# Will this change to a Trainium2 kernel pass its check?

The kernel runs 3 model parts in a row (loftr, citri, dsdec) on the 8 cores of one Trainium2 chip. It is written with Tile and Bass and kept as a source tree under src/, which a build step joins into one file. The check builds it, runs it in the instruction-level simulator with the race detector on, and compares the outputs with a reference. The source before the change passes.

## The change

~~~diff
--- a/src/citri/down.py
+++ b/src/citri/down.py
@@ -10,8 +10,9 @@
     k.nc.gpsimd.memset(a.pat[:, 0:6], 1.0).then_inc(k.pool, 1)
     k.nc.gpsimd.memset(a.pat[:, 6:7], 128.0).then_inc(k.pool, 1)
     k.nc.gpsimd.memset(a.pat[:, 7:14], 0.0).then_inc(k.pool, 1)
-    k.nc.sync.dma_start(out=a.brow[0:1, 0:2, :].rearrange("o i c -> o (i c)"), in_=k.ins["citri_b_down0"].rearrange("(o c) -> o c", o=1)).then_inc(k.small.bdown, 16)
     return n._replace(pool=n.pool + 3)
+def bias(k):
+    k.nc.sync.dma_start(out=k.a.brow[0:1, 0:2, :].rearrange("o i c -> o (i c)"), in_=k.ins["citri_b_down0"].rearrange("(o c) -> o c", o=1)).then_inc(k.small.bdown, 16)
 def rows(k, n, act):
     nc, a = k.nc, k.a
     out = [a.f32(BANK)[:, o * W:o * W + W] for o in range(8)]
--- a/src/citri/norm.py
+++ b/src/citri/norm.py
@@ -1,7 +1,7 @@
 from src.citri import conv
 from src.citri.config import ORDER, VEC
 from src.common import consts, norms
-def run(k, n, pe):
+def run(k, n, pe, wait, filled):
     nc, a = k.nc, k.a
     for i, (engine, copy, sem) in enumerate(((nc.scalar, nc.scalar.copy, k.act), (nc.vector, nc.vector.tensor_copy, k.dve), (nc.scalar, nc.scalar.copy, k.act))):
         engine.wait_ge(k.pe, pe - 2 + i)
@@ -12,10 +12,12 @@
     nc.tensor.wait_ge(k.act, n.act)
     nc.tensor.wait_ge(k.dve, n.dve)
     n = norms.mean(k, n, a.ones10[:], 2, 128, [a.ub[:, b, :] for b in range(8)], a.mu2[:])
-    consts.warm(k, 6, 24)
+    n = wait(n)
+    consts.warm(k, 6, 6)
     spans = (slice(0, 3), slice(3, 6), slice(6, 8))
     n = norms.center(k, n, [(src, a.c2[:, b, c], a.mu2[:, c], m) for i in range(3) for src, b, c, m in conv.parts(a, i)],
                      [(a.c2[:, s, :], a.c2q[:, s, :], 2 * i + 2) for i, s in enumerate(spans)])
+    n = filled(n)
     n = norms.deviation(k, n, a.ones10[:], 3, 128, [(a.c2q[:, b, :], n.act - 2 + b // 3) for b in range(8)], a.eps[:, 1:2], a.rs3[:])
     consts.warm(k, 6, 18)
     return norms.scale(k, n, a.c2, a.rs3[:], a.h3, 128, a.vc2, [VEC["g_a"] + b for b in ORDER])
--- a/src/citri/plan.py
+++ b/src/citri/plan.py
@@ -3,6 +3,6 @@
     "ones10 vc2 diag wup wdown wsq wex vr3 vc3 csb cs turn ub mu2 c2 c2q rs3 gb2 hid2 pat wq3 rot lat2 lat3 lat4 lat5 latT2 qs qpad whose "
 )
 PAIR = (
-    "ident brow pat y0o gb2 h3p psend vc2 wdown wsq ysb wuk wukT wkv lat3 lat4 lat5 latT3 latT4 latT5 "
+    "ident brow pat y0o gb2 h3p psend vc2 wdown wsq ysb wuk wukT wkv lat5 latT5 "
 )
 
--- a/src/common/arena.py
+++ b/src/common/arena.py
@@ -36,7 +36,7 @@
     ("x3f", [128, 8, 48], F32), ("x3", [128, 8, 48], BF), ("x3q", [128, 8, 48], BF), ("xg", [128, 16, 48], BF), ("r3", [128, 48], F32), ("r3c", [48, 1], F32),
     ("qn", [128, 2, 48], BF), ("qr", [64, 2, 48], BF), ("qs", [128, 8, 10, 6], BF), ("qall", [128, 8, 10, 6], BF), ("qpad", [128, 5, 6, 32], BF),
     ("kvs", [48, 72], BF), ("kvall", [6, 8, 72], BF), ("latn", [6, 576], BF), ("lsq", [6, 4], F32), ("krt", [64, 6], BF),
-    ("newT", [128, 5, 6], BF), ("P", [96, 2, 512], BF), ("smx", [96, 2, 8], F32), ("dg", [96, 2, 96], BF), ("PT", [128, 2, 4, 96], BF), ("pn", [96, 2, 6], BF), ("PTn", [6, 2, 96], BF), ("ctxT", [128, 4, 96], BF),
+    ("newT", [128, 5, 6], BF), ("P", [96, 2, 512], BF), ("smx", [96, 2, 8], F32), ("sown", [96, 2, 3], F32), ("snew", [96, 2], F32), ("dg", [96, 2, 96], BF), ("PT", [128, 2, 4, 96], BF), ("pn", [96, 2, 6], BF), ("PTn", [6, 2, 96], BF), ("ctxT", [128, 4, 96], BF),
     ("y2T", [128, 16, 48], BF), *((f"y2r{q}", [48, 512], BF) for q in range(4)), ("rotT", [64, 6, 512], BF),
 ]
 PSEND = [("psend", [128, 8, 128], BF)]
--- a/src/common/exchange.py
+++ b/src/common/exchange.py
@@ -6,7 +6,8 @@
             before()
         incs = [cc.remote_dma_broadcast_einops(dst, src, remote_sem=recv, **pattern) for (dst, src, pattern), recv in zip(moves, cc.sems)]
         for (dst, _, _), recv, inc in zip(moves, cc.sems, incs):
-            cc.wait_inc(recv, inc, acquire=[dst])
+            for _ in range(8):
+                cc.wait_inc(recv, inc // 8, acquire=[dst], block_collective=True)
         return cc.last_trigger
 GATHER = dict(repeat="R p f -> S p R f")
 def to_partner(k, ready, dst, src, there, credit=None):
--- a/src/common/softmax.py
+++ b/src/common/softmax.py
@@ -11,9 +11,8 @@
     nc.scalar.wait_ge(k.dve, dve)
     nc.scalar.activation(out=out, in_=src, func=AF.Exp, scale=scale, bias=stats[:, 1:2], accum_out=stats[:, 2:3]).then_inc(k.act, 1)
     return n._replace(act=n.act + 1)
-def late(k, n, src, stats, scale, pe, dve):
+def late(k, n, src, stats, scale, dve):
     nc = k.nc
-    nc.vector.wait_ge(k.pe, pe)
     nc.vector.wait_ge(k.dve, dve)
     nc.vector.tensor_scalar(stats[:, 3:4], src, stats[:, 0:1], -scale, OP.max, OP.mult).then_inc(k.dve, 1)
     nc.scalar.wait_ge(k.dve, n.dve + 1)
--- a/src/dsdec/cache.py
+++ b/src/dsdec/cache.py
@@ -17,13 +17,15 @@
             cols = [slice(128 * (2 * h + c), 128 * (2 * h + c) + 128) for c in range(2)]
             transposes.turn(k, pair[h], ((k.a.lat[first + i][:, j, cols[c]], c * 512 + j * 128) for c in range(2) for j in range(4))).then_inc(k.pe, 1)
     return n._replace(pe=n.pe + 2 * len(banks))
-def copied(k, n, first, banks, pe):
+def copied(k, n, first, banks, pe, alone=False):
     nc = k.nc
+    act, dve = (nc.scalar, nc.scalar.copy, k.act), (nc.vector, nc.vector.tensor_copy, k.dve)
     for i, (*pair, _, _) in enumerate(banks):
-        for h, (engine, copy, sem) in enumerate(((nc.scalar, nc.scalar.copy, k.act), (nc.vector, nc.vector.tensor_copy, k.dve))):
+        for h, (engine, copy, sem) in enumerate((dve if alone else act, dve)):
             engine.wait_ge(k.pe, pe + 2 * i + h + 1)
             copy(k.a.latT[first + i][:, 2 * h:2 * h + 2, :].rearrange("p c s -> p (c s)"), k.a.bf(pair[h])).then_inc(sem, 1)
-    return n._replace(act=n.act + len(banks), dve=n.dve + len(banks))
+    m = len(banks)
+    return n._replace(act=n.act + (0 if alone else m), dve=n.dve + (2 * m if alone else m))
 def latents(k, n, first, banks):
     banks = [(x, y, n.act + left, n.dve + left) for x, y, left in banks]
     return copied(k, turned(k, n, first, banks), first, banks, n.pe)
--- a/src/dsdec/latent.py
+++ b/src/dsdec/latent.py
@@ -18,9 +18,9 @@
     nc.vector.tensor_copy(a.krt[:], a.bf(0)[0:64, 24:30]).then_inc(k.dve, 1)
     nc.vector.tensor_copy(a.newT[:, 0:4, :], a.bf(0)[:, 0:24].rearrange("p (c b) -> p c b", c=4)).then_inc(k.dve, 1)
     return n._replace(pe=n.pe + 1, act=n.act + 3, dve=n.dve + 3)
-def rotary(k, n):
+def rotary(k, n, part):
     nc, a = k.nc, k.a
-    nc.tensor.wait_ge(k.dve, n.dve - 1)
+    nc.tensor.wait_ge(k.dve, part)
     nc.tensor.matmul(a.f32(1)[0:64, 0:6], a.turn[:], a.krt[:], start=True, stop=True).then_inc(k.pe, 1)
     nc.vector.wait_ge(k.pe, n.pe + 1)
     nc.vector.tensor_copy(a.newT[0:64, 4, :], a.f32(1)[0:64, 0:6]).then_inc(k.dve, 1)
--- a/src/dsdec/plan.py
+++ b/src/dsdec/plan.py
@@ -3,7 +3,7 @@
     "ident eps e2r sq sqb vc2 gl wex x3f x3 x3q xg vc3 r3 r3c ones10 wq3 wkv qn qr turn wukT rot rotT wuv0 wuv1 wuv2 wuv3 wgate wdown hid2 precv yT y0o y1T "
 )
 ATTEND = (
-    "ones5 ident eps qall qpad kvall latn lsq gc krt turn latT0 latT1 latT2 latT3 latT4 latT5 rotT newT P smx dg PT whose pn PTn lat0 lat1 lat2 lat3 lat4 lat5 ctxT wuv0 wuv1 wuv2 "
+    "ones5 ident eps qall qpad kvall latn lsq gc krt turn latT0 latT1 latT2 latT3 latT4 latT5 rotT newT P smx sown snew dg PT whose pn PTn lat0 lat1 lat2 lat3 lat4 lat5 ctxT wuv0 wuv1 wuv2 "
     "wuv3 wo3 wupg fall "
 )
 PROJECT = (
--- a/src/dsdec/scores.py
+++ b/src/dsdec/scores.py
@@ -1,3 +1,5 @@
+from src.common.gemm import product
+from src.common.ops import AX, OP
 BANKS, NEW = (4, 6), 5
 def pack(k, n):
     for h, (copy, sem) in enumerate(((k.nc.vector.tensor_copy, k.dve), (k.nc.scalar.copy, k.act))):
@@ -7,7 +9,7 @@
 def span(k, t):
     return k.a.f32(BANKS[t])[0:96, :]
 def new_span(k, t):
-    return k.a.f32(NEW)[0:96, t:t + 1]
+    return k.a.snew[:, t:t + 1]
 def past(k, n, t, parts):
     nc, a = k.nc, k.a
     for c in parts:
@@ -19,15 +21,18 @@
         ins.then_inc(k.pe, 1)
         n = n._replace(pe=n.pe + 1)
     return n
-def new(k, n):
+def new(k, n, keys):
     nc, a = k.nc, k.a
-    nc.tensor.wait_ge(k.dve, n.dve)
+    nc.tensor.wait_ge(k.dve, keys)
     for t in range(2):
-        for i in range(3):
-            b = 3 * t + i
-            for c in range(5):
-                p = 128 if c < 4 else 64
-                ins = nc.tensor.matmul(new_span(k, t)[32 * i:32 * i + 32], a.qpad[0:p, c, b, :], a.newT[0:p, c, b:b + 1], start=c == 0, stop=c == 4)
+        s = slice(3 * t, 3 * t + 3)
+        pieces = [(a.qpad[0:p, c, s, :].rearrange("p b r -> p (b r)"), a.newT[0:p, c, s]) for c, p in enumerate((128, 128, 128, 128, 64))]
+        ins = product(k, a.f32(NEW)[0:96, s], pieces)
     ins.then_inc(k.pe, 1)
-    return n._replace(pe=n.pe + 1)
+    nc.vector.wait_ge(k.pe, n.pe + 1)
+    own = a.whose[:, 0, 0:3].unsqueeze(1).broadcast_to([96, 2, 3])
+    nc.vector.tensor_tensor(a.sown[:], a.f32(NEW)[0:96, 0:6].rearrange("p (t i) -> p t i", t=2), own, OP.mult).then_inc(k.dve, 1)
+    nc.vector.wait_ge(k.dve, n.dve + 1)
+    nc.vector.tensor_reduce(a.snew[:], a.sown[:], AX.X, OP.add).then_inc(k.dve, 1)
+    return n._replace(pe=n.pe + 1, dve=n.dve + 2)
 
--- a/src/dsdec/weights.py
+++ b/src/dsdec/weights.py
@@ -5,8 +5,8 @@
     return softmax.maximum(k, n, span(k, t), k.a.smx[:, t, :], SCALE, pe)
 def powers(k, n, t, dve):
     return softmax.powers(k, n, span(k, t), k.a.P[:, t, :], k.a.smx[:, t, :], SCALE, dve)
-def late(k, n, t, pe, dve):
-    return softmax.late(k, n, new_span(k, t), k.a.smx[:, t, :], SCALE, pe, dve)
+def late(k, n, t, dve):
+    return softmax.late(k, n, new_span(k, t), k.a.smx[:, t, :], SCALE, dve)
 def factors(k, n, t, act):
     a = k.a
     return softmax.factors(k, n, a.smx[:, t, :], act, ((a.dg[:, t, :], a.ident[0:96, 0:96], 4), (a.pn[:, t, :], a.whose[:, t, :], 5)))
--- a/src/loftr/mlp.py
+++ b/src/loftr/mlp.py
@@ -3,7 +3,7 @@
 from src.loftr.config import NP, VEC
 from src.loftr.plan import WMDOWN, WMUP
 from src.common.gemm import block, product
-def norm(k, n):
+def norm(k, n, wait, filled):
     nc, a = k.nc, k.a
     half = [a.f32(5 + h)[:, 0:2 * NP].rearrange("p (b c) -> p b c", b=2) for h in range(2)]
     nc.vector.wait_ge(k.pe, n.pe - 1)
@@ -15,9 +15,10 @@
     nc.tensor.wait_ge(k.act, n.act)
     nc.tensor.wait_ge(k.dve, n.dve)
     n = norms.mean(k, n, a.ones5[:], 7, NP, [a.x1b[:, b, :] for b in range(4)], a.mu1[:])
-    consts.warm(k, 1, 16)
+    n = wait(n)
     n = norms.center(k, n, [(half[h], a.c1[:, 2 * h:2 * h + 2, :], a.mu1[:], 2) for h in range(2)],
                      [(a.c1[:, 2 * h:2 * h + 2, :], a.c1q[:, 2 * h:2 * h + 2, :], h + 1) for h in range(2)])
+    n = filled(n)
     n = norms.deviation(k, n, a.ones5[:], 0, NP, [(a.c1q[:, b, :], n.act - 1 + b // 2) for b in range(4)], a.eps[:, 0:1], a.rs2[:])
     consts.warm(k, 1, 16)
     return norms.scale(k, n, a.c1, a.rs2[:], a.h2, NP, a.vc1, [VEC["g_m"] + b for b in range(4)])
--- a/src/loftr/plan.py
+++ b/src/loftr/plan.py
@@ -4,6 +4,6 @@
     "gc csb lat0 lat1 latT0 latT1 "
 )
 DENSE = (
-    "ident e0 eps edge sall sn sd qT neg mixT x brow wo x1b ones5 mu1 c1 c1q rs2 h2 gb1 vc1 wmup hid1 wmdown y0c y0o "
+    "ident e0 eps edge latT3 latT4 sall sn sd qT neg mixT x brow wo x1b ones5 mu1 c1 c1q rs2 h2 gb1 vc1 wmup hid1 wmdown y0c y0o "
 )
 
--- a/src/schedule.py
+++ b/src/schedule.py
@@ -36,6 +36,12 @@
         n = state.blank(k, n)
         close(k, n, "state")
     return n
+def between(k, b, bank):
+    before = []
+    def wait(n):
+        before.append(n.pe)
+        return cache.turned(k, n, b, (bank,))
+    return wait, lambda n: cache.copied(k, n, b, (bank,), before[0], alone=True)
 def second(k, n):
     a = k.a
     with section(k, "dense", "0123", plan1.DENSE + plan2.DENSE, ("h3", 1, "h3 wuk", "4567"), ("y0r", 3, "y0r")):
@@ -53,17 +59,18 @@
         n = state.total(k, n)
         n = query.mix(k, n)
         n = o = oproj.run(k, n)
-        n = mlp.norm(k, n)
+        n = mlp.norm(k, n, *between(k, 3, (3, 4, 0, 0)))
         n = mlp.up(k, n)
         n = vectors.turn(k, n)
         n = mlp.down(k, n)
         stream.run(k, plan1.WMUP, load.weights(k, "w_mup", "w_mdown"))
         stream.run(k, plan2.WUP, load2.second(k, o.pe))
+        down.bias(k)
         n, ready = conv.edges(k, n)
         n = conv.run(k, n, ready, lambda n: out.copy(k, out.turn(k, n), n.pe + 1, k.mark.y0r))
         c = n.pe
         n = vectors.blank(k, n)
-        n = norm2.run(k, n, c)
+        n = norm2.run(k, n, c, *between(k, 4, (4, 5, 0, 0)))
         k.nc.vector.wait_ge(k.dve, n.dve)
         k.nc.vector.nop().then_inc(k.mark.h3, 1)
         n = u = up.run(k, n, True)
@@ -77,7 +84,7 @@
         load3.latent(k)
         n = vectors.pad(k, n, k.a.wgate)
         n = cache.keys(k, n, 4)
-        n = cache.latents(k, n, 3, ((6, 7, 0), (5, 4, 0), (6, 7, 1)))
+        n = cache.latents(k, n, 5, ((6, 7, 0),))
         before = n.act
         n = up.run(k, n, False, free, down.rows(k, n, before))
         n = n._replace(pe=n.pe + 1)
@@ -119,16 +126,16 @@
         n = u = scores.past(k, n, 0, range(5))
         n = latent.norm(k, n)
         n = scores.past(k, n, 1, range(2))
-        n = latent.rotary(k, n)
-        n = m = weights.maximum(k, n, 0, u.pe)
+        n = m = weights.maximum(k, n._replace(dve=n.dve), 0, u.pe)
+        n = r = latent.rotary(k, n, m.dve - 3)
+        n = e = weights.powers(k, n, 0, m.dve)
+        n = scores.new(k, n, r.dve)
         n = v = scores.past(k, n, 1, range(2, 5))
-        n = w = scores.new(k, n._replace(dve=m.dve - 2))._replace(dve=m.dve)
-        n = e = weights.powers(k, n, 0, m.dve)
-        n = q = weights.late(k, n, 0, w.pe, m.dve)
+        n = q = weights.late(k, n, 0, n.dve)
         n = x = weights.maximum(k, n, 1, v.pe)
         n = f = weights.factors(k, n, 0, q.act)
         n = weights.powers(k, n, 1, x.dve)
-        n = z = weights.late(k, n, 1, w.pe, x.dve)
+        n = z = weights.late(k, n, 1, x.dve)
         n = weights.turn(k, n, 0, f.dve)
         n = g = weights.factors(k, n, 1, z.act)
         n = weights.turn(k, n, 1, g.dve)
~~~

## Review

The change touches the exchange waits, the score path of dsdec, PSUM banks used during the norms, SBUF lifetimes and one bias load. Which sections, engine orders and semaphore counts does src/schedule.py set around these places?

~~~text
$ cat -n src/schedule.py | sed -n '1,80p'
1	from src.citri import conv, down, gate, pair, up
2	from src.citri import load as load2
3	from src.citri import norm as norm2
4	from src.citri import out as out2
5	from src.citri import plan as plan2
6	from src.common import consts, rows, stream
7	from src.common.kernel import START
8	from src.common.sections import close, section, solo
9	from src.dsdec import cache, context, final, latent, scores, vectors, weights
10	from src.dsdec import down as down3
11	from src.dsdec import load as load3
12	from src.dsdec import mlp as mlp3
13	from src.dsdec import oproj as oproj3
14	from src.dsdec import plan as plan3
15	from src.dsdec import query as query3
16	from src.loftr import kv, load, mlp, norm, oproj, out, query, state
17	from src.loftr import plan as plan1
18	def first(k):
19	    with section(k, "state", "01234567", plan1.STATE, ("state", 4, "ssend")):
20	        load.start(k)
21	        n = consts.fixed(k, START)
22	        k.nc.tensor.wait_ge(k.dve, 1)
23	        consts.warm(k, 3, 60)
24	        n, ready = norm.run(k, n)
25	        n = p = kv.project(k, n, ready)
26	        consts.warm(k, 5, 12)
27	        n = kv.counts(k, n)
28	        n = kv.activate(k, n, p.pe)
29	        n = kv.state(k, n, k.mark.state)
30	        n = query.project(k, n)
31	        n = cache.latents(k, n, 0, ((2, 3, 0), (6, 7, 0)))
32	        n = load2.taps(k, n)
33	        n = load2.columns(k, n)
34	        n = load.columns(k, n)
35	        n = consts.means(k, n)
36	        n = state.blank(k, n)
37	        close(k, n, "state")
38	    return n
39	def second(k, n):
40	    a = k.a
41	    with section(k, "dense", "0123", plan1.DENSE + plan2.DENSE, ("h3", 1, "h3 wuk", "4567"), ("y0r", 3, "y0r")):
42	        stream.behind(k, 1)
43	        n = vectors.columns(k, n)
44	        n = mlp.bias(k, n)
45	        n = norm2.bias(k, n)
46	        n = conv.diagonals(k, n, range(8))
47	        n = down.begin(k, n)
48	        stream.run(k, plan3.LAT[2], [load3.cache(k, 2)])
49	        stream.run(k, plan1.WO, load.weights(k, "w_o"))
50	        stream.run(k, plan3.LAT[3], [*(load3.cache(k, b) for b in range(3, 6)), load3.keys(k)])
51	        n = cache.latents(k, n, 2, ((1, 6, 0),))
52	        consts.warm(k, 5, 16)
53	        n = state.total(k, n)
54	        n = query.mix(k, n)
55	        n = o = oproj.run(k, n)
56	        n = mlp.norm(k, n)
57	        n = mlp.up(k, n)
58	        n = vectors.turn(k, n)
59	        n = mlp.down(k, n)
60	        stream.run(k, plan1.WMUP, load.weights(k, "w_mup", "w_mdown"))
61	        stream.run(k, plan2.WUP, load2.second(k, o.pe))
62	        n, ready = conv.edges(k, n)
63	        n = conv.run(k, n, ready, lambda n: out.copy(k, out.turn(k, n), n.pe + 1, k.mark.y0r))
64	        c = n.pe
65	        n = vectors.blank(k, n)
66	        n = norm2.run(k, n, c)
67	        k.nc.vector.wait_ge(k.dve, n.dve)
68	        k.nc.vector.nop().then_inc(k.mark.h3, 1)
69	        n = u = up.run(k, n, True)
70	        stream.run(k, plan3.WQ, load3.second(k, c))
71	        close(k, n, "dense")
72	    k.tc.no_sync_barrier()
73	    return n, [u.act - 3 + b for b in range(4)]
74	def half(k, n, free):
75	    with section(k, "pair", "0123", plan2.PAIR, ("gate", 3, "e2s hid2 wup wgate", "4567")):
76	        stream.behind(k, 2)
77	        load3.latent(k)
78	        n = vectors.pad(k, n, k.a.wgate)
79	        n = cache.keys(k, n, 4)
80	        n = cache.latents(k, n, 3, ((6, 7, 0), (5, 4, 0), (6, 7, 1)))
~~~

The lines show that the dense section declares its tiles in plan lists, and that lat3, lat4 and lat5 load at line 50 before the norms at 56 and 66 that would now transpose lat3 and lat4. What do the pair section and the attention section do after line 80, and in which order do the score steps stand?

~~~text
$ cat -n src/schedule.py | sed -n '80,159p'
80	        n = cache.latents(k, n, 3, ((6, 7, 0), (5, 4, 0), (6, 7, 1)))
81	        before = n.act
82	        n = up.run(k, n, False, free, down.rows(k, n, before))
83	        n = n._replace(pe=n.pe + 1)
84	        n = gate.sums(k, n, k.mark.gate)
85	        m, act = n, n.act
86	        n = down.partial(k, n, range(1), act)
87	        n = gate.squeeze(k, n, k.mark.gate)
88	        n = down.partial(k, n, range(1, 8), act)
89	        close(k, n, "pair")
90	    return n
91	def third(k, n):
92	    a = k.a
93	    with section(k, "gate", "01234567", plan3.GATE, ("kvs", 1, "kvs"), ("qs", 2, "qs"), ("y1r", 1, "y1r")):
94	        stream.behind(k, 3)
95	        stream.run(k, plan3.WUV, load3.third(k))
96	        n = down.own(k, n, range(6))
97	        n = gate.excite(k, n)
98	        n = w = down.own(k, n, range(6, 8))
99	        n = gate.forward(k, n)
100	        n = f = query3.norm(k, n)
101	        n = h = down.scaled(k, n, w.pe)
102	        n = query3.project(k, n, f, k.mark.kvs)
103	        n = query3.absorb(k, n, k.mark.qs)
104	        k.nc.tensor.wait_ge(k.mark.qs, 2)
105	        n = g = down.gated(k, n, h.act)
106	        n = cache.rotary(k, n, (1, 2, 3))
107	        n = out2.turn(k, n, g.dve, k.mark.y1r)
108	        close(k, n, "gate")
109	    return n
110	def fourth(k, n):
111	    with section(k, "attend", "0123456", plan3.ATTEND, ("mixs", 1, "mixs")):
112	        stream.behind(k, 4)
113	        stream.run(k, plan3.WO, load3.fourth(k))
114	        n = p = scores.pack(k, n)
115	        n = final.blank(k, n)
116	        n = vectors.pad(k, n, k.a.wupg)
117	        k.nc.tensor.wait_ge(k.act, p.act)
118	        k.nc.tensor.wait_ge(k.dve, p.dve)
119	        n = u = scores.past(k, n, 0, range(5))
120	        n = latent.norm(k, n)
121	        n = scores.past(k, n, 1, range(2))
122	        n = latent.rotary(k, n)
123	        n = m = weights.maximum(k, n, 0, u.pe)
124	        n = v = scores.past(k, n, 1, range(2, 5))
125	        n = w = scores.new(k, n._replace(dve=m.dve - 2))._replace(dve=m.dve)
126	        n = e = weights.powers(k, n, 0, m.dve)
127	        n = q = weights.late(k, n, 0, w.pe, m.dve)
128	        n = x = weights.maximum(k, n, 1, v.pe)
129	        n = f = weights.factors(k, n, 0, q.act)
130	        n = weights.powers(k, n, 1, x.dve)
131	        n = z = weights.late(k, n, 1, w.pe, x.dve)
132	        n = weights.turn(k, n, 0, f.dve)
133	        n = g = weights.factors(k, n, 1, z.act)
134	        n = weights.turn(k, n, 1, g.dve)
135	        n = context.context(k, n)
136	        n = context.mix(k, n, k.mark.mixs)
137	        consts.warm(k, 3, 24)
138	        close(k, n, "attend")
139	    return n
140	def run(k):
141	    a = k.a
142	    n = first(k)
143	    state.gather(k)
144	    stream.release(k)
145	    n, free = second(k, n)
146	    with solo(k, "rows0", k.y0[:, :], a.y0r[:]):
147	        rows.send(k, out.places(k, k.y0), k.far.y0, k.sent.y0)
148	        k.nc.gpsimd.nop().then_inc(k.mark.rows0, 1)
149	    k.tc.no_sync_barrier()
150	    pair.norm(k)
151	    stream.release(k)
152	    n = half(k, n, free)
153	    gate.gather(k)
154	    stream.release(k)
155	    pair.parts(k, n)
156	    got = []
157	    query3.scatter(k, lambda: got.append(third(k, n)))
158	    (n,) = got
159	    stream.release(k)
~~~

The section order of the first half is known, with the norms at lines 56 and 66 ahead of the pair section. Which lines of src/common/exchange.py hold the waits on the exchange?

~~~text
$ grep -rnE . src/common/exchange.py
1:from src.common.cores import CHIP_ARMS, engines, target
2:EVERY = [list(range(8))]
3:def broadcast(tc, *moves, before=None):
4:    with tc.collective(replica_groups=EVERY, shared_outs=[dst for dst, _, _ in moves], sems=len(moves)) as cc:
5:        if before:
6:            before()
7:        incs = [cc.remote_dma_broadcast_einops(dst, src, remote_sem=recv, **pattern) for (dst, src, pattern), recv in zip(moves, cc.sems)]
8:        for (dst, _, _), recv, inc in zip(moves, cc.sems, incs):
9:            cc.wait_inc(recv, inc, acquire=[dst])
10:        return cc.last_trigger
11:GATHER = dict(repeat="R p f -> S p R f")
12:def to_partner(k, ready, dst, src, there, credit=None):
13:    pool = k.nc.gpsimd
14:    for arm in pool.switch_core_id(n=CHIP_ARMS):
15:        other = target(arm, arm.logical % 8 ^ 1)
16:        assert engines(arm, arm.logical % 8 ^ 1) == 16
17:        for sem, value in ready:
18:            pool.wait_ge(sem, value)
19:        pool.remote_dma(dst, src, remote_sem=there, local_sem=k.sent.pair, **other)
20:        if credit:
21:            pool.remote_sem_update(remote_sem=credit, local_sem=k.sent.pair, **other)
~~~

The lines show one wait_inc per destination with the whole increment, while the change makes eight waits of an eighth each; the fourth section's order is lines 119 to 134. Where does the library define wait_inc, and which lines treat block_collective and waits that different increments can meet?

~~~text
$ grep -rnE 'def wait_inc|block_collective|different increments|ambiguous|def remote_dma_broadcast_einops' lib/concourse
(library or docs, not printed)
~~~

Line 9 of src/common/exchange.py is the wait that the change splits, and the library definition has not been read yet. Which lines of src/dsdec/latent.py set latent norm, rotary and newT, on which engines, for the reordered score path?

~~~text
$ grep -rnE . src/dsdec/latent.py
1:from src.common.ops import AF, OP
2:def norm(k, n):
3:    nc, a = k.nc, k.a
4:    kv = a.kvall[:].rearrange("b r c -> b (r c)")
5:    nc.scalar.activation(out=a.latn[:, 0:512], in_=kv[:, 0:512], func=AF.Square, accum_out=a.lsq[:, 0:1]).then_inc(k.act, 1)
6:    nc.scalar.wait_ge(k.act, n.act + 1)
7:    nc.scalar.activation(out=a.lsq[:, 1:2], in_=a.lsq[:, 0:1], func=AF.Ln, scale=1 / 512, bias=a.eps[0:6, 1:2]).then_inc(k.act, 1)
8:    nc.scalar.wait_ge(k.act, n.act + 2)
9:    nc.scalar.activation(out=a.lsq[:, 2:3], in_=a.lsq[:, 1:2], func=AF.Exp, scale=-0.5).then_inc(k.act, 1)
10:    nc.vector.wait_ge(k.act, n.act + 3)
11:    nc.vector.scalar_tensor_tensor(a.latn[:, 0:512], kv[:, 0:512], a.lsq[:, 2:3], a.gc[:], OP.mult, OP.mult).then_inc(k.dve, 1)
12:    nc.tensor.transpose(a.bf(0)[0:64, 24:30], kv[:, 512:576], a.ident[0:6, 0:6])
13:    nc.tensor.wait_ge(k.dve, n.dve + 1)
14:    for c in range(4):
15:        ins = nc.tensor.transpose(a.bf(0)[:, c * 6:c * 6 + 6], a.latn[:, c * 128:c * 128 + 128], a.ident[0:6, 0:6])
16:    ins.then_inc(k.pe, 1)
17:    nc.vector.wait_ge(k.pe, n.pe + 1)
18:    nc.vector.tensor_copy(a.krt[:], a.bf(0)[0:64, 24:30]).then_inc(k.dve, 1)
19:    nc.vector.tensor_copy(a.newT[:, 0:4, :], a.bf(0)[:, 0:24].rearrange("p (c b) -> p c b", c=4)).then_inc(k.dve, 1)
20:    return n._replace(pe=n.pe + 1, act=n.act + 3, dve=n.dve + 3)
21:def rotary(k, n):
22:    nc, a = k.nc, k.a
23:    nc.tensor.wait_ge(k.dve, n.dve - 1)
24:    nc.tensor.matmul(a.f32(1)[0:64, 0:6], a.turn[:], a.krt[:], start=True, stop=True).then_inc(k.pe, 1)
25:    nc.vector.wait_ge(k.pe, n.pe + 1)
26:    nc.vector.tensor_copy(a.newT[0:64, 4, :], a.f32(1)[0:64, 0:6]).then_inc(k.dve, 1)
27:    return n._replace(pe=n.pe + 1, dve=n.dve + 1)
~~~

The grep pointed to lib/concourse/tile.py lines 727 to 806. Open hazards: split exchange waits that another sender's increment may meet, latT3 and latT4 bytes in the dense section, the lat loads, the moved brow load, and newT readiness. What does a wait with block_collective count and hold?

~~~text
$ cat -n lib/concourse/tile.py | sed -n '727,806p'
(library or docs, not printed)
~~~

The latent lines show krt at count 2 and newT at count 3 of norm's three vector steps, and the rotary copy adding one more. Which PSUM banks do the conv lines fill, given that the change transposes into banks 4 and 5 before the centering?

~~~text
$ grep -rnE . src/citri/conv.py
1:from src.citri.config import CONV_N, FIRST, ORDER, OWN_IN, OWN_OUT, TAPS
2:from src.common.ops import OP, spread
3:from src.common.gemm import product
4:BANKS = (0, 1, 7)
5:def diagonals(k, n, blocks):
6:    for b in blocks:
7:        taps = k.a.vc2[:, 0:88].rearrange("p (j b) -> p j b", b=8)[:, :, b]
8:        k.nc.gpsimd.affine_select(out=k.a.diag[:, b], in_=spread(taps, 2, 128), compare_op=OP.is_equal, fill=0.0, base=0,
9:                                  pattern=[[0, TAPS], [-1, 128]], channel_multiplier=1).then_inc(k.pool, 1)
10:    return n._replace(pool=n.pool + len(blocks))
11:def edges(k, n):
12:    nc, a = k.nc, k.a
13:    early, late = (128, 5, 2), (122, 6, 3)
14:    for engine, sem, h, (first, m, e) in ((nc.gpsimd, k.pool, 0, early), (nc.gpsimd, k.pool, 0, late), (nc.vector, k.dve, 1, early), (nc.gpsimd, k.pool, 1, late)):
15:        cols = a.y0c[:, 2 * h:2 * h + 2, first:first + m]
16:        engine.wait_ge(*((k.act, n.act) if h else (k.dve, n.dve)))
17:        engine.tensor_scalar(cols, cols, a.edge[:, e:e + 1], None, OP.mult).then_inc(sem, 1)
18:    at = 0
19:    for first, m in OWN_IN:
20:        nc.gpsimd.tensor_copy(a.y0o[:, :, at:at + m], a.y0c[:, :, first:first + m]).then_inc(k.pool, 1)
21:        at += m
22:    ready = (((k.pool, n.pool + 2),), ((k.pool, n.pool + 3), (k.dve, n.dve + 1)))
23:    return n._replace(dve=n.dve + 1, pool=n.pool + 5), ready
24:def run(k, n, ready, half):
25:    nc, a = k.nc, k.a
26:    for s, b in enumerate(ORDER):
27:        for sem, value in ready[s // 4] if s % 4 == 0 else ():
28:            nc.tensor.wait_ge(sem, value)
29:        out = a.f32(BANKS[s // 3])[:, (s % 3) * CONV_N:(s % 3 + 1) * CONV_N]
30:        ins = product(k, out, ((a.diag[:, b, j, :], a.y0c[:, b % 4, FIRST + j:FIRST + j + CONV_N]) for j in range(TAPS)))
31:        if s in (2, 5, 7):
32:            ins.then_inc(k.pe, 1)
33:            n = n._replace(pe=n.pe + 1)
34:        if s == 4:
35:            n = half(n)
36:    return n
37:def parts(a, i):
38:    out, at, m = [], 0, (3, 3, 2)[i]
39:    bank = a.f32(BANKS[i])[:, 0:m * CONV_N].rearrange("p (b c) -> p b c", b=m)
40:    for first, n in OWN_OUT:
(43 lines in all)
~~~

The wait executes on Pool and the conv lines take banks 0, 1 and 7, so banks 4 and 5 are outside the conv sums; out.turn's bank is still open. Which documentation lines say how the detector treats a wait below the total that several senders reach?

~~~text
$ grep -rnE '[Ss]emaphore race|[Rr]acy wait|race detector|partial (wait|count)|any (order|of the senders|sender)|(which|several|different) (peers?|senders?|increments)' docs
(library or docs, not printed)
~~~

Whether readers of banks 3, 4 and 5 are done before the new transposes is open. Which lines in src/loftr name a PSUM bank with a literal or a bank list, so that the holders of banks 3, 4 and 5 can be seen?

~~~text
$ grep -rnE '(f32|bf)\([^)]*\)|BANKS? *=|BANKS?, .*=|def (turned|copied|latents|turn|copy|between)\(' src/loftr
src/loftr/norm.py:32:        src = a.bf(4 * t + b // 2)[:, b % 2 * 128:b % 2 * 128 + m]
src/loftr/query.py:12:            out = a.f32(4 + h)[:, (b % 2) * NP:(b % 2) * NP + NP]
src/loftr/query.py:17:        nc.vector.tensor_scalar(a.neg[:, h, 0:2 * NP], a.f32(4 + h)[:, 0:2 * NP], 0.0, None, OP.min).then_inc(k.dve, 1)
src/loftr/query.py:24:        nc.vector.scalar_tensor_tensor(out, a.f32(4 + h)[:, 0:2 * NP], 0.0, ek, OP.max, OP.add).then_inc(k.dve, 1)
src/loftr/query.py:34:                ins = nc.tensor.matmul(a.f32(bank + h)[:, (g % 2) * NP:(g % 2) * NP + NP], w[:, g, :], a.qT[:, g, :], start=True, stop=True)
src/loftr/query.py:38:        nc.scalar.activation(out=den, in_=a.f32(3 + h)[:, 0:2 * NP], func=AF.Ln, scale=SMALL, bias=a.eps[:, 2:3]).then_inc(k.act, 1)
src/loftr/query.py:43:        nc.vector.tensor_tensor(a.mixT[:, 2 * h:2 * h + 2, :].rearrange("p b c -> p (b c)"), a.f32(1 + h)[:, 0:2 * NP], den, OP.mult).then_inc(k.dve, 1)
src/loftr/kv.py:9:            out = a.f32(banks[t])[:m, :]
src/loftr/kv.py:20:    keys = [a.f32(KEYS[t])[:m, :] for t, (_, m) in enumerate(TILES)]
src/loftr/kv.py:30:        v = a.f32(VALUES[t])[:m, :].rearrange("p (g c) -> p g c", g=4)
src/loftr/kv.py:42:            out = a.f32(h)[:, (g % 2) * 129:(g % 2) * 129 + 129]
src/loftr/kv.py:45:        p = a.f32(h)[:, 0:258].rearrange("p (g c) -> p g c", g=2)
src/loftr/mlp.py:8:    half = [a.f32(5 + h)[:, 0:2 * NP].rearrange("p (b c) -> p b c", b=2) for h in range(2)]
src/loftr/mlp.py:32:        out = a.f32(1 + o % 4)
src/loftr/mlp.py:48:        out = a.f32(5 + o // 2)[:, at:at + NP]
src/loftr/mlp.py:53:        src = a.f32(5 + o // 2)[:, (o % 2) * NP:(o % 2) * NP + NP]
src/loftr/state.py:12:    out = a.f32(0)[:, 0:260]
src/loftr/out.py:5:def turn(k, n):
src/loftr/out.py:10:def copy(k, n, pe, mark):
src/loftr/out.py:13:        k.nc.vector.tensor_copy(k.a.y0r[row:row + m, min(i, 1), :], k.a.bf(bank)[:m, at:at + 512]).then_inc(mark, 1)
src/loftr/oproj.py:8:        return nc.tensor.matmul(a.f32(5 + b // 2)[:, at + cols.start:at + cols.stop], w, x, start=start, stop=stop, skip_group_check=True)
~~~

The docs lines order PSUM per bank and quadrant and said nothing on waits below a total; loftr's mlp.up refills banks 1 to 4, and out.copy's bank stayed a variable. How does the library judge a wait that different increments meet?

~~~text
$ grep -rnE '[Ss]emaphore ?[Rr]ace|SemaphoreRace|[Rr]acy|intermediate (value|count)|below the total|partial (wait|arrival)|some of the (peers|senders|arrivals)' lib/concourse
(library or docs, not printed)
~~~

The library lines show that a SemaphoreRace exception exists but not its rule, so the split waits of src/common/exchange.py stay the heaviest hazard. Which lines of src/ show the users of brow and bdown, the banks of out.turn, and the lat waits of cache.turned?

~~~text
$ grep -rnE 'in enumerate\(banks|brow\b|small\.bdown|small\.lat|, bank\b.* in |bank = |latT?\[first|wait_inc|block_collective|broadcast\(' src
src/citri/down.py:13:    k.nc.sync.dma_start(out=a.brow[0:1, 0:2, :].rearrange("o i c -> o (i c)"), in_=k.ins["citri_b_down0"].rearrange("(o c) -> o c", o=1)).then_inc(k.small.bdown, 16)
src/citri/down.py:26:            nc.tensor.wait_ge(k.small.bdown, 16)
src/citri/down.py:29:                nc.tensor.matmul(out[i], a.brow[:, i // 4, i % 4 * 128:i % 4 * 128 + 128], a.pat[:], start=i == 0, stop=False, skip_group_check=True)
src/citri/gate.py:28:    exchange.broadcast(k.tc, (k.a.e2r[:], k.a.e2s[:], exchange.GATHER))
src/citri/plan.py:6:    "ident brow pat y0o gb2 h3p psend vc2 wdown wsq ysb wuk wukT wkv lat3 lat4 lat5 latT3 latT4 latT5 "
src/citri/conv.py:39:    bank = a.f32(BANKS[i])[:, 0:m * CONV_N].rearrange("p (b c) -> p b c", b=m)
src/common/arena.py:15:    ("e0", [128, 182], BF), ("edge", [128, 4], F32), ("eps", [128, 4], F32), ("brow", [128, 4, 512], BF),
src/common/arena.py:98:        self.bank = [nc.alloc_psum_tensor(f"bank{i}", [128, 512], F32) for i in range(BANKS)]
src/common/consts.py:9:    for t, v in ((a.ones5[:], 1 / 512), (a.brow[:], 0.0), (a.e0[:], 0.0)):
src/common/exchange.py:3:def broadcast(tc, *moves, before=None):
src/common/exchange.py:9:            cc.wait_inc(recv, inc, acquire=[dst])
src/loftr/query.py:13:            ins = product(k, out, [(block(a.brow, 2, b), a.e0[:])] + [(block(a.wq, i, b), a.hT[:, i, :]) for i in range(4)])
src/loftr/query.py:29:        for i, (w, bank) in enumerate(((a.sd, 3), (a.sn, 1))):
src/loftr/kv.py:10:            product(k, out, [(a.e0[:, 0:m], a.brow[:, i, :], (sem, 32))] +
src/loftr/state.py:9:    exchange.broadcast(k.tc, (k.a.sall[:], k.a.ssend[:].rearrange("p g c -> p (g c)"), exchange.GATHER))
src/loftr/plan.py:3:    "ident ones5 ones10 ones11 e0 eps edge x vr1 vr1b brow vc1 xh st1 mv1 rs1 hT neg ek kk vv qT sn sd wk wv wq vr2 vr2b vc2 gl vr3 "
src/loftr/plan.py:7:    "ident e0 eps edge sall sn sd qT neg mixT x brow wo x1b ones5 mu1 c1 c1q rs2 h2 gb1 vc1 wmup hid1 wmdown y0c y0o "
src/loftr/load.py:14:        engine.dma_start(out=a.brow[0:1, i, :], in_=ins["loftr_" + name].rearrange("(o c) -> o c", o=1)).then_inc(sem, 16)
src/loftr/out.py:6:    for (first, m), bank, at, _ in PIECES:
src/loftr/out.py:7:        ins = transposes.turn(k, bank, ((k.a.y0c[:, b, first:first + m], at + b * 128) for b in range(4)))
src/loftr/out.py:12:    for i, ((_, m), bank, at, row) in enumerate(PIECES):
src/loftr/oproj.py:13:        add(b, a.brow[:, 3, c], a.e0[:])
src/dsdec/query.py:33:    nc.tensor.wait_ge(k.small.latent, 16)
src/dsdec/query.py:61:    exchange.broadcast(k.tc, (k.a.kvall[:], k.a.kvs[:], dict(rearrange="R (S b) c -> S b R c")),
src/dsdec/mlp.py:27:    for w, load, bank in ((a.wgate, WGATE, 2), (a.wupg, WUP, 3)):
src/dsdec/mlp.py:34:    for i, (out, bank) in enumerate(((a.gt, 2), (a.ut, 3))):
src/dsdec/mlp.py:45:    return exchange.broadcast(k.tc, (k.a.hidall[:], k.a.hid3[:].rearrange("p o t -> p (o t)"), exchange.GATHER))
src/dsdec/weights.py:15:    bank = a.f32(2 + t)
src/dsdec/cache.py:7:    transposes.turn(k, bank, ((a.wuk[:, c, h, :], h * 512 + c * 128) for h in range(2) for c in range(4))).then_inc(k.pe, 1)
src/dsdec/cache.py:12:    for i, (*pair, act, dve) in enumerate(banks):
src/dsdec/cache.py:18:            transposes.turn(k, pair[h], ((k.a.lat[first + i][:, j, cols[c]], c * 512 + j * 128) for c in range(2) for j in range(4))).then_inc(k.pe, 1)
src/dsdec/cache.py:22:    for i, (*pair, _, _) in enumerate(banks):
src/dsdec/cache.py:25:            copy(k.a.latT[first + i][:, 2 * h:2 * h + 2, :].rearrange("p c s -> p (c s)"), k.a.bf(pair[h])).then_inc(sem, 1)
src/dsdec/cache.py:34:        bank = a.bf(banks[i])
src/dsdec/load.py:13:    k.nc.sync.dma_start(out=k.a.wkv[:], in_=k.ins["dsdec_w_kv"].rearrange("(b p) c -> p b c", p=128)).then_inc(k.small.latent, 16)
src/dsdec/context.py:10:            bank = a.f32(c // 2)
src/dsdec/oproj.py:5:    return exchange.broadcast(k.tc, (k.a.mixall[:], k.a.mixs[:].rearrange("p h b -> p (h b)"), exchange.GATHER))
src/dsdec/oproj.py:16:    exchange.broadcast(k.tc, (k.a.oall[:], k.a.os[:].rearrange("p i t -> p (i t)"), exchange.GATHER))
~~~

The brow users read rows 0 to 1, 2 and 3, down.rows waits for bdown at line 26, and out.turn's banks and cache.turned's load wait were not shown. Which documentation lines state the rule of SemaphoreRace or a wait met by differing increments?

~~~text
$ grep -rnE 'SemaphoreRace|semaphore[^.|]*(ambiguous|unordered|satisf|met by|concurrent|two engines|several|different)|wait[^.|]*(which|different|several|some) (of the )?(increments|senders|peers|DMAs)|remote_wait_inc|wait_inc' docs
(library or docs, not printed)
~~~

The documentation lines did not state the rule of SemaphoreRace. Open: the banks of out.turn, cache.turned's load wait, the space for latT3 and latT4, and that rule. Does the check object to waits on fractions of an exchange that several senders increment?

## Verdict

1. src/common/exchange.py line 9 waits once for the whole inc, and that marker executes nothing. The change makes eight executing Pool waits, each for inc // 8, on a slot that EVERY (line 2, eight cores) shares. A count below the total can likely be reached by different senders' increments, because nothing read orders them. The detector's rule was not read, so this is the heaviest risk and still open; it likely fires as a semaphore race.
2. Scores: latent.norm's krt copy is vector step 2 and newT's is step 3. The old code took m.dve - 2 as the rotary copy's count, so maximum likely adds 2; m.dve - 3 then names step 2, krt. r.dve covers the rotary copy into newT. The first added vector step waits for PE and the second for the first, and late waits for a vector count after them. Closed on that count.
3. Transposes inside citri's norm use banks 4 and 5; conv holds 0, 1 and 7 (conv.py line 4). out.turn's banks were not shown: open. In loftr's norm they use 3 and 4 while half holds 5 and 6; mlp.up refills 1 to 4 and its waits were not read: open.
4. brow: citri's down.rows reads rows 0 and 1 after bdown (down.py line 26), oproj reads row 3, loftr query row 2. The later load likely breaks nothing.
5. The space for latT3 and latT4 in the dense section and the load wait of cache.turned were not read: open, likely harmless.

Forecast: semaphore race.

## The check

~~~text
tile_stack_loftr_citri_dsdec.py: 49 modules, 1636 lines
E   concourse.bass_interp.WorkerRaceCondition: Worker process crashed during simulation: 1 (exit code 1), 4 (exit code 1), 6 (exit code 1), 7 (exit code 1)
E   Worker 1 raised bass_rust.SemaphoreRace: Pool (I-645) waits for semaphore $167 collective_0_88 >= 2, which can be met by core 6 (I-639) (incremented it to 2) and also by core 0 (I-639) (incremented it to 6): on hardware the wait may pass after either.
E   (The other workers' errors are in this exception's `raised`, and on stderr.)
1 failed
~~~

## Finding the cause

The check objects: a Pool wait for >= 2 on $167 can be met by core 6's increment to 2 or core 0's to 6. Which lines of check.log name the failing waits of every worker, and does any other kind of error stand there?

~~~text
$ grep -rnE 'SemaphoreRace|RaceCondition|Error|can be met|exchange\.py|line [0-9]+, in' check.log
30:bass_rust.SemaphoreRace: Pool (I-645) waits for semaphore $167 collective_0_88 >= 2, which can be met by core 5 (I-639) (incremented it to 2) and also by core 6 (I-639) (incremented it to 4): on hardware the wait may pass after either.
44:bass_rust.SemaphoreRace: Pool (I-645) waits for semaphore $167 collective_0_88 >= 2, which can be met by core 6 (I-639) (incremented it to 2) and also by core 3 (I-639) (incremented it to 6): on hardware the wait may pass after either.
58:bass_rust.SemaphoreRace: Pool (I-645) waits for semaphore $167 collective_0_88 >= 2, which can be met by core 3 (I-639) (incremented it to 2) and also by core 5 (I-639) (incremented it to 6): on hardware the wait may pass after either.
72:bass_rust.SemaphoreRace: Pool (I-645) waits for semaphore $167 collective_0_88 >= 2, which can be met by core 6 (I-639) (incremented it to 2) and also by core 0 (I-639) (incremented it to 6): on hardware the wait may pass after either.
86:E   concourse.bass_interp.WorkerRaceCondition: Worker process crashed during simulation: 1 (exit code 1), 4 (exit code 1), 6 (exit code 1), 7 (exit code 1)
87:E   Worker 1 raised bass_rust.SemaphoreRace: Pool (I-645) waits for semaphore $167 collective_0_88 >= 2, which can be met by core 6 (I-639) (incremented it to 2) and also by core 0 (I-639) (incremented it to 6): on hardware the wait may pass after either.
~~~

The log shows four SemaphoreRace reports (lines 30, 44, 58 and 72), with worker 1's repeated in the summary at line 87; each is on collective_0_88 at >= 2, which increments of two different cores can meet, and the only other error name that matched is the WorkerRaceCondition of line 86, which wraps them. How do the loop and its wait stand now in src/common/exchange.py?

~~~text
$ cat -n src/common/exchange.py | sed -n '1,14p'
1	from src.common.cores import CHIP_ARMS, engines, target
2	EVERY = [list(range(8))]
3	def broadcast(tc, *moves, before=None):
4	    with tc.collective(replica_groups=EVERY, shared_outs=[dst for dst, _, _ in moves], sems=len(moves)) as cc:
5	        if before:
6	            before()
7	        incs = [cc.remote_dma_broadcast_einops(dst, src, remote_sem=recv, **pattern) for (dst, src, pattern), recv in zip(moves, cc.sems)]
8	        for (dst, _, _), recv, inc in zip(moves, cc.sems, incs):
9	            for _ in range(8):
10	                cc.wait_inc(recv, inc // 8, acquire=[dst], block_collective=True)
11	        return cc.last_trigger
12	GATHER = dict(repeat="R p f -> S p R f")
13	def to_partner(k, ready, dst, src, there, credit=None):
14	    pool = k.nc.gpsimd
~~~

The lines show eight executing waits of inc // 8 at lines 9 and 10 of src/common/exchange.py, one loop per destination. The patch puts back one wait for the whole inc without block_collective and leaves the rest of the change. Does the check pass on that?

The message names SemaphoreRace: Pool instruction I-645 waits for $167 collective_0_88 >= 2, and on worker 1 that count can be met by core 6, which raised it to 2, or by core 0, which raised it to 6. Lines 9 and 10 of src/common/exchange.py bring this about. They split the arrivals of one slot into eight waits of inc // 8, and block_collective=True makes each an executing Pool wait. The senders of the slot are unordered among themselves, and the message names increments of two cores that can each meet the wait, so a count below the total proves no particular arrival. The change to those lines set it off; the old line waited once for the whole inc, which needs every increment that it announces, and executed nothing itself.

~~~diff
--- a/src/common/exchange.py
+++ b/src/common/exchange.py
@@ -6,8 +6,7 @@
             before()
         incs = [cc.remote_dma_broadcast_einops(dst, src, remote_sem=recv, **pattern) for (dst, src, pattern), recv in zip(moves, cc.sems)]
         for (dst, _, _), recv, inc in zip(moves, cc.sems, incs):
-            for _ in range(8):
-                cc.wait_inc(recv, inc // 8, acquire=[dst], block_collective=True)
+            cc.wait_inc(recv, inc, acquire=[dst])
         return cc.last_trigger
 GATHER = dict(repeat="R p f -> S p R f")
 def to_partner(k, ready, dst, src, there, credit=None):
~~~

The SemaphoreRace on collective_0_88 should go away, because one wait for the whole count cannot be met by a part of the senders. The check likely passes; the unread banks of out.turn and the unread waits of mlp.up are part of the remaining risk.

~~~text
tile_stack_loftr_citri_dsdec.py: 49 modules, 1635 lines
Relative error of output 0 in the simulator: 2.717e-03
Relative error of output 1 in the simulator: 4.004e-03
Relative error of output 2 in the simulator: 4.575e-03
1 passed
~~~

## Why

In broadcast in src/common/exchange.py, the change replaced the one wait_inc for the whole inc of each destination with eight waits for inc // 8, each with block_collective=True. The check stopped with SemaphoreRace: on worker 1, Pool waited for $167 collective_0_88 >= 2, which core 6 could meet by raising it to 2 and core 0 by raising it to 6. The one patch restored the single wait without the flag, kept the rest of the change, and passed. It took back split and flag together, so the runs do not isolate whether one executing wait for the whole inc would pass. In these runs, eight flagged waits for eighths on a slot that several cores increment failed, while one unflagged wait for the whole inc held.

Read before the verdict: src/schedule.py:1-80, src/schedule.py:80-159, lib/concourse/tile.py:727-806.
